# Will this change to a Trainium2 kernel pass its check?

The kernel runs 3 model parts in a row (unet, mamba780, pythia1b) on the 8 cores of one Trainium2 chip. It is written with Tile and Bass and kept as a source tree under src/, which a build step joins into one file. The check builds it, runs it in the instruction-level simulator with the race detector on, and compares the outputs with a reference. The source before the change passes.

## The change

~~~diff
--- a/src/mamba/gate.py
+++ b/src/mamba/gate.py
@@ -1,8 +1,12 @@
 from src.common.kernel import ACT, ALU, BF
 from src.mamba.config import MINE
-def silu(k, c, bank):
+def copy_z(k, c, bank):
     k.act.wait_ge(k.sem("mj.pe"), 9 - c)
-    k.act.activation(k.sb["sz"][:, c], bank[:, 0:MINE], ACT.Silu, scale=k.sb["rst"][:, c : c + 1]).then_inc(k.sem("mg.ac"), 1)
+    k.act.wait_ge(k.sem("mn.pool"), 1)
+    k.act.activation(k.sb["sz"][:, c], bank[:, 0:MINE], ACT.Identity, scale=k.sb["rst"][:, c : c + 1]).then_inc(k.sem("mg.z"), 1)
+def silu(k, c):
+    k.act.wait_ge(k.sem("mg.z"), 3 - c)
+    k.act.activation(k.sb["sz"][:, c], k.sb["sz"][:, c], ACT.Silu).then_inc(k.sem("mg.ac"), 1)
 def gate(k, c, bank):
     s, v, a = k.sb, k.dve, k.act
     v.wait_ge(k.sem("ms.pe"), 10 - 2 * c)
--- a/src/mamba/plan.py
+++ b/src/mamba/plan.py
@@ -25,8 +25,7 @@
     ("dx", (P, 18), F32), ("dl", (P, 18), F32), ("dt", (P, 18), F32), ("da", (P, 18), F32), ("na", (P, 6), F32), ("nrl", (P, 18), F32),
     ("tot", (P, 18), F32), ("er", (P, 18), F32), ("de", (P, 18), F32), ("et", (P, 18), F32), ("ssq", (P, 3), F32),
     ("ssg", (P, 8, 3), F32), ("rs", (P, 3), F32), ("rs24", (24, 1), F32), ("selx", (P, 4, OUT_B), F32)])
-EARLY = UNET_LOADS
-FIRST = EARLY + 1
+FIRST = UNET_LOADS
 L_Z, L_ZX, L_U, L_UX, L_BC, L_BCX, L_DT, L_DTX, L_O = range(FIRST, FIRST + 9)
 LOADS = FIRST + 9
 def _rows(dst, src):
--- a/src/pythia/plan.py
+++ b/src/pythia/plan.py
@@ -1,6 +1,7 @@
 from src.common.arena import pack
 from src.common.kernel import BF, F32, P
-from src.mamba.plan import EARLY, LOADS as MAMBA_LOADS
+from src.mamba.plan import LOADS as MAMBA_LOADS
+from src.unet.plan import EARLY
 from src.pythia.config import CHUNKS, HEAD, NROWS, OWN, TOK, UP
 PLAN = pack("PK", 0, [("kT", (P, 2, TOK, 128), BF), ("pwq", (P, CHUNKS, HEAD), BF), ("pwk", (P, CHUNKS, HEAD), BF), ("pwv", (P, CHUNKS, HEAD), BF),
                       ("vp", (P, TOK, HEAD), BF)])
@@ -17,7 +18,7 @@
 PLAN += pack("MA", 7680, [("rv", (P, 8, 2 * TOK), F32), ("y2row", (TOK, 2048), BF), ("po", (P, CHUNKS, TOK), F32), ("ysl", (P, 2, TOK), F32),
                           ("y2s", (TOK, HEAD), BF), ("lnst", (TOK, 24), F32), ("lnmv", (TOK, 2), F32), ("lnr", (TOK, 1), F32), ("smx", (TOK, 4), F32)])
 L_KP = EARLY
-L_Q, L_K, L_V, L_VP, L_UP0, L_UP1, L_PO, L_DN0, L_DN1 = range(MAMBA_LOADS, MAMBA_LOADS + 9)
+L_K, L_Q, L_V, L_VP, L_UP0, L_UP1, L_PO, L_DN0, L_DN1 = range(MAMBA_LOADS, MAMBA_LOADS + 9)
 def _thirds(dst, src, cuts):
     return [(dst[:, a:b], src[:, a:b]) for a, b in zip(cuts, cuts[1:])]
 def _rows(x):
--- a/src/schedule.py
+++ b/src/schedule.py
@@ -17,39 +17,41 @@
     load.vectors(k)
     k.act.wait_ge(arrival(k, 0, "B"), 16)
     prep.dmas(k)
-    p_prep.dmas(k)
     conv.convolve1(k)
     after_gather(k, 0)
-    stream.issue(k, unet.L_C2, weights[unet.L_C2 : unet.L_KS])
+    stream.issue(k, unet.L_C2, weights[unet.L_C2 : unet.EARLY])
+    stream.issue(k, pythia.L_KP, pythia.early(k))
     conv.block2(k)
     prep.columns(k, k.ps[7])
     prep.diagonals(k)
-    k.pe.wait_ge(k.sem("un.h"), 2)
-    p_prep.columns(k, k.ps[1])
     after_gather(k, 1)
-    stream.issue(k, unet.L_KS, weights[unet.L_KS :])
-    stream.issue(k, pythia.L_KP, pythia.early(k))
+    stream.issue(k, unet.L_KS, weights[unet.EARLY :])
+    inputs = mamba.loads(k)
+    stream.issue(k, mamba.L_Z, inputs[0:2])
     conv.convolve2(k)
     conv.block3(k)
-    k.pe.wait_ge(k.sem("pp.dv"), 1)
-    p_prep.keys(k, (k.ps[0], k.ps[1]))
-    k.pe.wait_ge(k.sem("pk.ac"), 6)
+    p_prep.dmas(k)
     after_gather(k, 2)
-    stream.issue(k, mamba.FIRST, mamba.loads(k))
+    stream.issue(k, mamba.L_U, inputs[2:])
     stream.issue(k, mamba.L_O, mamba.output_loads(k))
+    stream.issue(k, pythia.L_K, pythia.resident(k, "k"))
     attention.run(k)
     conv.send(k, 3, "gB", 256)
     prep.gains(k)
     prep.repeats(k)
+    k.pe.wait_ge(k.sem("un.h"), 8)
+    p_prep.columns(k, k.ps[5])
+    p_prep.keys(k, (k.ps[0], k.ps[1]))
     after_gather(k, 3)
     stream.issue(k, pythia.L_Q, pythia.resident(k, "q"))
     output.project(k)
 def mamba_layer(k, y0):
     b = k.ps
     after_gather(k, 4)
-    stream.issue(k, pythia.L_K, pythia.resident(k, "kvp"))
+    stream.issue(k, pythia.L_V, pythia.resident(k, "vp"))
     stream.issue(k, pythia.L_UP0, pythia.up(k, 0))
     stream.issue(k, pythia.L_UP1, pythia.up(k, 1))
+    k.pe.wait_ge(k.sem("pk.ac"), 6)
     output.turn_rows(k)
     norm.squares(k)
     proj.begin(k)
@@ -66,34 +68,43 @@
     decay.cumulate(k, b[0])
     for x in range(2):
         m_conv.scale(k, x)
-    for g, m in ((0, 1), (1, 2)):
-        decay.fades(k, g, (b[7], b[0])[g % 2])
+    for m in (1, 2):
         proj.channels(k, b[3 + m], 384 + 128 * m)
+    decay.fades(k, 0, b[7])
+    proj.gate(k, b[6], 2, "mn.dv", 2)
+    gate.copy_z(k, 2, b[6])
     for x in (3, 4):
         m_conv.scale(k, x)
-    for g, tiles in ((2, (0, 1)), (3, (2,)), (4, (3, 4))):
-        decay.fades(k, g, (b[7], b[0])[g % 2])
-        for x in tiles:
-            m_conv.taps(k, x)
+    decay.fades(k, 1, b[0])
+    m_conv.taps(k, 0)
+    m_conv.taps(k, 1)
+    proj.gate(k, b[6], 1, "mg.z", 1)
+    decay.fades(k, 2, b[7])
+    gate.copy_z(k, 1, b[6])
+    m_conv.taps(k, 2)
+    decay.fades(k, 3, b[0])
+    proj.gate(k, b[6], 0, "mg.z", 2)
+    gate.copy_z(k, 0, b[6])
+    decay.fades(k, 4, b[7])
+    m_conv.taps(k, 3)
+    m_conv.taps(k, 4)
     load_table(k, SILU)
     for x in range(5):
         m_conv.activate(k, x)
-    proj.gate(k, b[6], 2, "mn.dv", 2)
+    m_output.residual24(k, b[0])
+    k.pe.wait_ge(k.sem("mg.z"), 3)
+    m_output.residual(k, b[6])
+    k.sp.wait_ge(k.sem("mo.xp"), 1)
+    k.sp.wait_ge(k.sem("mj.pe"), 9)
+    weights = pythia.last(k)
+    stream.issue(k, pythia.L_PO, weights[0:2])
     ssd.link(k, b[7])
     ssd.turn(k)
-    proj.gate(k, b[1], 1, "mc.ac", 1)
-    m_output.residual24(k, b[0])
-    m_output.residual(k, b[3])
-    weights = pythia.last(k)
     ssd.values(k)
-    proj.gate(k, b[2], 0, "mc.ac", 2)
-    k.sp.wait_ge(k.sem("mo.xp"), 1)
-    k.sp.wait_ge(k.sem("mj.pe"), 9)
-    stream.issue(k, pythia.L_PO, weights[0:2])
-    gate.silu(k, 2, b[6])
+    gate.silu(k, 2)
     ssd.states(k, b[7], b[0])
-    for i, bank in ((1, b[1]), (0, b[2])):
-        gate.silu(k, i, bank)
+    for c in (1, 0):
+        gate.silu(k, c)
     ssd.inside(k, 2, b[4])
     ssd.carried(k, 2, b[7])
     gate.gate(k, 2, b[4])
@@ -102,23 +113,23 @@
     ssd.inside(k, 0, b[3])
     gate.turn(k, 2, b[6])
     ssd.carried_dve(k, 1, b[0])
+    on_rank0_wait(k, "un.rows", got)
     gate.send24(k)
     for c, bank, out in ((1, b[5], b[1]), (0, b[3], b[2])):
         gate.gate(k, c, bank)
         gate.turn(k, c, out)
     k.pe.wait_ge(k.sem("mg.out"), 1)
     m_output.last24(k, b[4])
+    p_prep.gains(k)
+    k.sp.wait_ge(k.sem("un.own"), 16)
     m_output.hand_over(k)
-    p_prep.gains(k)
-    k.pool.wait_ge(k.sem("mo.r"), 32)
-    gate.send(k)
-    k.sp.wait_ge(k.sem("mo.r"), 32)
-    stream.issue(k, pythia.L_DN1, weights[2:])
-    k.sp.wait_ge(k.sem("un.own"), 16)
-    on_rank0_wait(k, "un.rows", got)
 def pythia_layer(k, y1):
     b = k.ps
     load_table(k, EXP)
+    k.pool.wait_ge(k.sem("mo.r"), 32)
+    gate.send(k)
+    k.sp.wait_ge(k.sem("mg.r"), 32)
+    stream.issue(k, pythia.L_DN1, pythia.last(k)[2:])
     p_output.begin(k)
     p_norm.statistics(k)
     p_norm.turn(k, "xh", b[3], "pn.dv", 7)
--- a/src/unet/output.py
+++ b/src/unet/output.py
@@ -5,12 +5,17 @@
 from src.unet.plan import L_O
 def project(k):
     pe, v, s, o, y, g, vec = k.pe, k.dve, k.sb, k.sem("un.o"), k.sem("un.y"), k.sb["gB"], k.sb["vec"]
-    for piece, value in (("A", 32), ("F", 64), ("B", 32)):
-        pe.wait_ge(arrival(k, 3, piece), value)
+    def part(chunks, a, b, first, last):
+        for ch in chunks:
+            mm = pe.matmul(k.ps[2][:, a:b], s["wo"][:, ch, 0:128], g[:, ch, COL + a : COL + b], start=(first and ch == 0), stop=(last and ch == 7), skip_group_check=True)
+        return mm
     pe.wait_ge(ring(k, L_O), TURN * (L_O // RING + 1))
-    for ch in range(CHUNKS):
-        mm = pe.matmul(k.ps[2][:], s["wo"][:, ch, 0:128], g[:, ch, COL : COL + 512], start=(ch == 0), stop=(ch == 9))
-    mm.then_inc(o, 1)
+    pe.wait_ge(arrival(k, 3, "A"), 32)
+    part(range(8), 0, 256, True, False)
+    pe.wait_ge(arrival(k, 3, "F"), 64)
+    part((8, 9), 0, 512, False, False)
+    pe.wait_ge(arrival(k, 3, "B"), 32)
+    part(range(8), 256, 512, False, True).then_inc(o, 1)
     for ch in range(CHUNKS):
         for j in range(4):
             at = COL + 128 * j
--- a/src/unet/plan.py
+++ b/src/unet/plan.py
@@ -53,8 +53,8 @@
     ("ptc", (P, 4, 512), BF, "MA", 12288),
     ("yT", (P, CHUNKS, 384), BF, "YT", 0),
 ]
-L_C1, L_C2, L_Q, L_QS, L_K, L_KS, L_V, L_VS, L_O = 0, 3, 6, 7, 8, 9, 10, 11, 12
-LOADS = 13
+L_C1, L_C2, L_Q, L_QS, L_K, EARLY, L_KS, L_V, L_VS, L_O = 0, 3, 6, 7, 8, 9, 10, 11, 12, 13
+LOADS = 14
 def _rows(dst, src):
     by = src.rearrange("(r q) n -> r q n", q=160)
     return [(dst[:, 0:8], src.rearrange("(r q) n -> q r n", q=160)[0:128])] + [(dst[:, 8 + h], by[:, 128 + h : 160 : 2]) for h in range(2)]
@@ -71,6 +71,6 @@
     last = w["o"].rearrange("(k q) n -> k q n", q=320)[:, 128:192].rearrange("k (x h) n -> k x (h n)", h=2)
     wo = s["wo"]
     out.append([(wo[:, 0:8:2], by[0:128]), (wo[:, 1:8:2], by[192:320]), (wo[:, 8:10].rearrange("p h n -> p (h n)"), last)])
-    assert len(out) == LOADS
+    assert len(out) == LOADS - 1
     return out
 
~~~

## Review

The diff adds gate.copy_z and moves proj.gate, decay.fades, m_output.residual and stream.issue groups inside src/schedule.py. In which order does mamba_layer issue them today, which banks does each call take, and what stands before and after the moved calls?

~~~text
$ cat -n src/schedule.py | sed -n '46,125p'
46	    output.project(k)
47	def mamba_layer(k, y0):
48	    b = k.ps
49	    after_gather(k, 4)
50	    stream.issue(k, pythia.L_K, pythia.resident(k, "kvp"))
51	    stream.issue(k, pythia.L_UP0, pythia.up(k, 0))
52	    stream.issue(k, pythia.L_UP1, pythia.up(k, 1))
53	    output.turn_rows(k)
54	    norm.squares(k)
55	    proj.begin(k)
56	    got = output.send_rows(k, y0)
57	    proj.dt(k, b[0])
58	    proj.channels(k, b[3], 384)
59	    norm.sums(k, b[7])
60	    for x in range(2):
61	        proj.channels(k, b[1 + x], 768 + 128 * x)
62	    norm.spread(k, b[6])
63	    decay.steps(k, b[0])
64	    m_conv.pad(k)
65	    m_conv.scale(k, 2)
66	    decay.cumulate(k, b[0])
67	    for x in range(2):
68	        m_conv.scale(k, x)
69	    for g, m in ((0, 1), (1, 2)):
70	        decay.fades(k, g, (b[7], b[0])[g % 2])
71	        proj.channels(k, b[3 + m], 384 + 128 * m)
72	    for x in (3, 4):
73	        m_conv.scale(k, x)
74	    for g, tiles in ((2, (0, 1)), (3, (2,)), (4, (3, 4))):
75	        decay.fades(k, g, (b[7], b[0])[g % 2])
76	        for x in tiles:
77	            m_conv.taps(k, x)
78	    load_table(k, SILU)
79	    for x in range(5):
80	        m_conv.activate(k, x)
81	    proj.gate(k, b[6], 2, "mn.dv", 2)
82	    ssd.link(k, b[7])
83	    ssd.turn(k)
84	    proj.gate(k, b[1], 1, "mc.ac", 1)
85	    m_output.residual24(k, b[0])
86	    m_output.residual(k, b[3])
87	    weights = pythia.last(k)
88	    ssd.values(k)
89	    proj.gate(k, b[2], 0, "mc.ac", 2)
90	    k.sp.wait_ge(k.sem("mo.xp"), 1)
91	    k.sp.wait_ge(k.sem("mj.pe"), 9)
92	    stream.issue(k, pythia.L_PO, weights[0:2])
93	    gate.silu(k, 2, b[6])
94	    ssd.states(k, b[7], b[0])
95	    for i, bank in ((1, b[1]), (0, b[2])):
96	        gate.silu(k, i, bank)
97	    ssd.inside(k, 2, b[4])
98	    ssd.carried(k, 2, b[7])
99	    gate.gate(k, 2, b[4])
100	    ssd.inside(k, 1, b[5])
101	    ssd.carried_pe(k, 1, b[0])
102	    ssd.inside(k, 0, b[3])
103	    gate.turn(k, 2, b[6])
104	    ssd.carried_dve(k, 1, b[0])
105	    gate.send24(k)
106	    for c, bank, out in ((1, b[5], b[1]), (0, b[3], b[2])):
107	        gate.gate(k, c, bank)
108	        gate.turn(k, c, out)
109	    k.pe.wait_ge(k.sem("mg.out"), 1)
110	    m_output.last24(k, b[4])
111	    m_output.hand_over(k)
112	    p_prep.gains(k)
113	    k.pool.wait_ge(k.sem("mo.r"), 32)
114	    gate.send(k)
115	    k.sp.wait_ge(k.sem("mo.r"), 32)
116	    stream.issue(k, pythia.L_DN1, weights[2:])
117	    k.sp.wait_ge(k.sem("un.own"), 16)
118	    on_rank0_wait(k, "un.rows", got)
119	def pythia_layer(k, y1):
120	    b = k.ps
121	    load_table(k, EXP)
122	    p_output.begin(k)
123	    p_norm.statistics(k)
124	    p_norm.turn(k, "xh", b[3], "pn.dv", 7)
125	    p_norm.affine(k, 0, "ha", b[3])
~~~

The printed order puts residual24 on b[0] and residual on b[3] after ssd.turn; the change puts them before ssd.link, residual on b[6], with decay.fades alternating b[7] and b[0] ahead. Which lines define and wait inside decay under src/mamba?

~~~text
$ grep -rnE '^def |wait_ge|then_inc|matmul\(|transpose\(|sem_clear|activation\(' src/mamba/decay.py
2:def blocks(ap):
4:def steps(k, bank):
6:    a.wait_ge(k.sem("mp.dv"), 5)
7:    a.activation(s["na"][:], s["b18"][:, 6:12], ACT.Exp).then_inc(ac, 1)
8:    v.wait_ge(k.sem("mj.pe"), 1)
9:    v.wait_ge(k.sem("mn.pool"), 1)
10:    v.tensor_tensor(blocks(s["dx"][:]), blocks(bank[:, 0:18]), s["rst"][:].unsqueeze(2).to_broadcast([128, 3, 6]), ALU.mult).then_inc(dv, 1)
11:    v.wait_ge(dv, 1)
12:    v.tensor_tensor(blocks(s["dx"][:]), blocks(s["dx"][:]), s["b18"][:, 0:6].unsqueeze(1).to_broadcast([128, 3, 6]), ALU.add).then_inc(dv, 1)
13:    a.wait_ge(dv, 2)
14:    a.activation(s["dl"][:], s["dx"][:], ACT.Abs).then_inc(ac, 1)
15:    a.wait_ge(ac, 2)
16:    a.activation(s["dl"][:], s["dl"][:], ACT.Exp, scale=-1.0).then_inc(ac, 1)
17:    a.wait_ge(ac, 3)
18:    a.activation(s["dl"][:], s["dl"][:], ACT.Ln, bias=1.0).then_inc(ac, 1)
19:    v.wait_ge(ac, 4)
20:    v.scalar_tensor_tensor(s["dt"][:], s["dx"][:], 0.0, s["dl"][:], ALU.max, ALU.add).then_inc(dv, 1)
21:    v.wait_ge(dv, 3)
23:    v.scalar_tensor_tensor(blocks(s["da"][:]), blocks(s["dt"][:]), -1.0, na, ALU.mult, ALU.mult).then_inc(dv, 1)
24:    v.wait_ge(dv, 4)
25:    v.tensor_copy(s["dah"][:], s["da"][:]).then_inc(dv, 1)
26:    v.wait_ge(dv, 5)
27:    v.tensor_tensor(s["dal"][:], s["da"][:], s["dah"][:], ALU.subtract).then_inc(dv, 1)
28:def cumulate(k, bank):
30:    pe.wait_ge(dv, 4)
31:    pe.matmul(bank[:, 0:18], s["tri"][:], s["da"][:])
32:    pe.matmul(bank[:, 18:36], s["ones_f"][:], s["da"][:]).then_inc(k.sem("md.pe"), 1)
33:    v.wait_ge(k.sem("md.pe"), 1)
34:    v.tensor_scalar(s["nrl"][:], bank[:, 0:18], -1.0, None, ALU.mult).then_inc(dv, 1)
35:    v.tensor_copy(s["tot"][:], bank[:, 18:36]).then_inc(dv, 1)
36:    v.wait_ge(dv, 8)
37:    v.tensor_tensor(s["de"][:], s["tot"][:], s["nrl"][:], ALU.add).then_inc(dv, 1)
38:    a.wait_ge(dv, 9)
39:    a.activation(s["er"][:], s["nrl"][:], ACT.Exp, scale=-1.0).then_inc(ac, 1)
40:    a.activation(s["de"][:], s["de"][:], ACT.Exp).then_inc(ac, 1)
41:    a.activation(s["et"][:], s["tot"][:], ACT.Exp).then_inc(ac, 1)
42:def fades(k, g, bank):
46:        pe.wait_ge(k.sem("md.dv"), 9)
48:        pe.wait_ge(fa, 4 * (g - 1))
49:    pe.matmul(bank[:, 0 : 128 * n], s["eye_bf"][:], s["mask4"][:, 0 : 128 * n], start=True, stop=False)
(44 lines in all)
~~~

The change moves m_output.residual24 and m_output.residual ahead of ssd.link and gives residual bank b[6], which held the z gate. What do these functions read, write and wait for on each engine?

~~~text
$ cat -n src/mamba/output.py | sed -n '1,60p'
1	from src.common.exchange import to_rank0
2	from src.common.kernel import ALU, AXIS, BF
3	from src.common.stream import RING, TURN, ring
4	from src.mamba.config import EPS, INNER, OUT, OUT_A, OUT_B
5	from src.mamba.plan import L_O
6	PICK = (0, 1, 8, 9)
7	def residual(k, bank):
8	    s, pe = k.sb, k.pe
9	    for c in range(3):
10	        for i, ch in enumerate(PICK):
11	            mm = pe.matmul(bank[:, OUT_B * c : OUT_B * c + OUT_B], s["yT"][:, ch, 128 * c : 128 * c + 128], s["sel"][:, i], start=(i == 0), stop=(i == 3))
12	    mm.then_inc(k.sem("mo.xp"), 1)
13	    k.dve.wait_ge(k.sem("mo.xp"), 1)
14	    k.dve.tensor_copy(s["xb"][:].rearrange("p c n -> p (c n)"), bank[:, 0 : 3 * OUT_B]).then_inc(k.sem("mo.x"), 1)
15	def residual24(k, bank):
16	    s, pe, b, eye = k.sb, k.pe, bank[:].bitcast(BF), k.sb["eye_bf"]
17	    pe.transpose(b[0:24, 0:128], s["x0"][:, 360:384], eye[:])
18	    pe.transpose(b[0:24, 128:160], s["x1"][64:96, 104:128], eye[64:96, 64:96])
19	    for i, ch in enumerate(PICK):
20	        mm = pe.matmul(bank[0:24, 128 : 128 + OUT_B], s["yT"][:, ch, 360:384], s["sel"][:, i], start=(i == 0), stop=(i == 3))
21	    mm.then_inc(k.sem("mo.pe24"), 1)
22	    v = k.dve
23	    v.wait_ge(k.sem("mo.pe24"), 1)
24	    v.tensor_copy(s["x24"][:, 0:OUT_A], b[0:24, 0:OUT_A])
25	    v.tensor_copy(s["x24"][:, OUT_A:OUT], bank[0:24, 128 : 128 + OUT_B]).then_inc(k.sem("mo.dv24"), 1)
26	def scale(k, out, sums, dv, value, pool):
27	    v = k.dve
28	    v.tensor_reduce(out, sums, AXIS.X, ALU.add).then_inc(dv, 1)
29	    v.wait_ge(dv, value - 1)
30	    v.tensor_scalar(out, out, 1.0 / INNER, EPS, ALU.mult, ALU.add).then_inc(dv, 1)
31	    k.pool.wait_ge(dv, value)
32	    k.pool.tensor_tensor(out, out, k.sb["neghalf"][0 : out.shape[0], 0:1], ALU.pow).then_inc(pool, 1)
33	def last24(k, bank):
34	    s, pe, v = k.sb, k.pe, k.dve
35	    pe.wait_ge(ring(k, L_O), TURN * (L_O // RING + 1))
36	    pe.wait_ge(k.sem("mg.r24"), 32)
37	    for kk in range(24):
38	        mm = pe.matmul(bank[0:24, 0:OUT], s["G24"][:, kk], s["wom"][:, kk], start=(kk == 0), stop=(kk == 23))
39	    mm.then_inc(k.sem("mo.pe24"), 1)
40	    v.wait_ge(k.sem("mg.r24"), 32)
41	    scale(k, s["rs24"][:], s["ssg24"][:], k.sem("mo.dv24"), 3, k.sem("mo.pool24"))
42	    v.wait_ge(k.sem("mo.pool24"), 1)
43	    v.wait_ge(k.sem("mo.pe24"), 2)
44	    v.scalar_tensor_tensor(s["y24"][:], bank[0:24, 0:OUT], s["rs24"][:], s["x24"][:], ALU.mult, ALU.add).then_inc(k.sem("mo.dv24"), 1)
45	def hand_over(k):
46	    p, x, y = k.pool, k.sb["xrow"], k.sb["y24"]
47	    p.wait_ge(k.sem("mo.dv24"), 4)
48	    how = dict(remote_sem=k.sem("mo.r"), local_sem=k.sem("mg.l"), repeat="R p c -> S p (R c)")
49	    p.remote_dma_broadcast_einops(x[:, 0 : 8 * OUT_A], y[:, 0:OUT_A], **how)
50	    p.remote_dma_broadcast_einops(x[:, 8 * OUT_A :], y[:, OUT_A:OUT], **how)
51	def block_scale(k, c):
52	    k.dve.wait_ge(k.sem("mg.r"), 32)
53	    scale(k, k.sb["rs"][:, c : c + 1], k.sb["ssg"][:, :, c], k.sem("mo.dv"), 6 - 2 * c, k.sem("mo.pool"))
54	def project(k, c, bank):
55	    s, pe = k.sb, k.pe
56	    pe.wait_ge(k.sem("mg.r"), 32)
57	    for kk in range(24):
58	        mm = pe.matmul(bank[:, 0:OUT], s["G"][:, kk, 128 * c : 128 * c + 128], s["wom"][:, kk], start=(kk == 0), stop=(kk == 23))
59	    mm.then_inc(k.sem("mo.pe"), 1)
60	def evacuate(k, c, bank):
~~~

m_output.residual24 (src/mamba/output.py lines 15 to 21) has no PE wait before its transposes into the bank, and residual (lines 7 to 12) has none either, so whatever stands ahead on PE must order them. In decay.fades, which engine reads the bank, what counts does it raise, and which fa value does group 4 wait for?

~~~text
$ cat -n src/mamba/decay.py | sed -n '28,66p'
28	def cumulate(k, bank):
29	    s, pe, v, a, dv, ac = k.sb, k.pe, k.dve, k.act, k.sem("md.dv"), k.sem("md.ac")
30	    pe.wait_ge(dv, 4)
31	    pe.matmul(bank[:, 0:18], s["tri"][:], s["da"][:])
32	    pe.matmul(bank[:, 18:36], s["ones_f"][:], s["da"][:]).then_inc(k.sem("md.pe"), 1)
33	    v.wait_ge(k.sem("md.pe"), 1)
34	    v.tensor_scalar(s["nrl"][:], bank[:, 0:18], -1.0, None, ALU.mult).then_inc(dv, 1)
35	    v.tensor_copy(s["tot"][:], bank[:, 18:36]).then_inc(dv, 1)
36	    v.wait_ge(dv, 8)
37	    v.tensor_tensor(s["de"][:], s["tot"][:], s["nrl"][:], ALU.add).then_inc(dv, 1)
38	    a.wait_ge(dv, 9)
39	    a.activation(s["er"][:], s["nrl"][:], ACT.Exp, scale=-1.0).then_inc(ac, 1)
40	    a.activation(s["de"][:], s["de"][:], ACT.Exp).then_inc(ac, 1)
41	    a.activation(s["et"][:], s["tot"][:], ACT.Exp).then_inc(ac, 1)
42	def fades(k, g, bank):
43	    s, pe, a, fp, fa = k.sb, k.pe, k.act, k.sem("mf.pe"), k.sem("mf.ac")
44	    n = 4 if g < 4 else 2
45	    if g == 0:
46	        pe.wait_ge(k.sem("md.dv"), 9)
47	    elif g >= 2:
48	        pe.wait_ge(fa, 4 * (g - 1))
49	    pe.matmul(bank[:, 0 : 128 * n], s["eye_bf"][:], s["mask4"][:, 0 : 128 * n], start=True, stop=False)
50	    for i in range(n):
51	        q = 4 * g + i
52	        for term in ("dah", "dal"):
53	            mm = pe.matmul(bank[:, 128 * i : 128 * i + 128], s[term][:, q : q + 1].to_broadcast([128, 128]), s["tri_bf"][:], start=False,
54	                           stop=(i == n - 1 and term == "dal"))
55	    mm.then_inc(fp, 1)
56	    a.wait_ge(fp, g + 1)
57	    for i in range(n):
58	        q = 4 * g + i
59	        a.activation(s["E"][:, q], bank[:, 128 * i : 128 * i + 128], ACT.Exp, bias=s["nrl"][:, q : q + 1]).then_inc(fa, 1)
~~~

The old order put ssd.link and ssd.turn between decay.fades and residual24 on b[0]; the new order leaves residual24 behind fades, taps, load_table and activate. Which PE waits in ssd.link and ssd.turn ordered the old residual24 after the last reader of b[0], and which mc.ac values do they take?

~~~text
$ cat -n src/mamba/ssd.py | sed -n '1,60p'
1	from src.common.kernel import ALU, BF
2	from src.mamba.config import HEAD, HEADS, MINE
3	def heads(ap):
4	    return ap.rearrange("p (h e) -> p h e", h=HEADS)
5	def over(col, c, n):
6	    return col[:, HEADS * c : HEADS * c + HEADS].unsqueeze(2).to_broadcast([128, HEADS, n])
7	def link(k, bank):
8	    s, pe, a, v = k.sb, k.pe, k.act, k.dve
9	    pe.wait_ge(k.sem("mc.ac"), 2)
10	    for c in range(3):
11	        t = slice(128 * c, 128 * c + 128)
12	        mm = pe.matmul(bank[:, t], s["putT"][:, t], s["getT"][:, t])
13	    mm.then_inc(k.sem("ms.pe"), 1)
14	    a.wait_ge(k.sem("ms.pe"), 1)
15	    a.copy(s["link"][:], bank[:, 0:384]).then_inc(k.sem("ms.ac"), 1)
16	    v.wait_ge(k.sem("ms.ac"), 1)
17	    for c in range(3):
18	        v.wait_ge(k.sem("mf.ac"), 6 * c + 6)
19	        e = s["E"][:, 6 * c : 6 * c + 6]
20	        v.tensor_tensor(e, e, s["link"][:, 128 * c : 128 * c + 128].unsqueeze(1).to_broadcast([128, HEADS, 128]), ALU.mult).then_inc(k.sem("ms.dv"), 1)
21	def turn(k):
22	    s, pe, sp = k.sb, k.pe, k.sem("ms.pe")
23	    b4, b5, eye = k.ps[4][:].bitcast(BF), k.ps[5][:].bitcast(BF), s["eye_bf"]
24	    pe.wait_ge(k.sem("mc.ac"), 5)
25	    for c in range(3):
26	        for m in range(3):
27	            dst = (b4[:, 512 * c : 512 * c + 384] if c < 2 else b5[:, 0:384])[:, 128 * m : 128 * m + 128]
28	            mm = pe.transpose(dst, s["valT"][:, m, 128 * c : 128 * c + 128], eye[:])
29	        if c == 1:
30	            mm.then_inc(sp, 1)
31	    for c in range(2):
32	        mm = pe.transpose(b5[:, 512 + 128 * c : 640 + 128 * c], s["putT"][:, 128 * c : 128 * c + 128], eye[:])
33	    mm.then_inc(sp, 1)
34	def values(k):
35	    s, v, a, sp, dv = k.sb, k.dve, k.act, k.sem("ms.pe"), k.sem("ms.dv")
36	    b4, b5 = k.ps[4][:].bitcast(BF), k.ps[5][:].bitcast(BF)
37	    a.wait_ge(sp, 3)
38	    a.copy(s["put2"][:].rearrange("p c n -> p (c n)"), b5[:, 512:768]).then_inc(k.sem("ms.ac"), 1)
39	    v.wait_ge(sp, 2)
40	    for c in range(2):
41	        v.tensor_tensor(heads(s["vald"][:, c]), heads(b4[:, 512 * c : 512 * c + 384]), over(s["dt"], c, HEAD), ALU.mult).then_inc(dv, 1)
42	    v.wait_ge(k.sem("md.ac"), 7)
43	    for c in range(2):
44	        v.wait_ge(dv, 4 + c)
45	        v.tensor_tensor(heads(s["vald2"][:, c]), heads(s["vald"][:, c]), over(s["de"], c, HEAD), ALU.mult).then_inc(dv, 1)
46	    v.wait_ge(k.sem("ms.ac"), 2)
47	    v.tensor_tensor(heads(s["vald"][:, 2]), heads(b5[:, 0:384]), over(s["dt"], 2, HEAD), ALU.mult).then_inc(dv, 1)
48	def states(k, bank1, bank2):
49	    s, pe, v, sp, dv = k.sb, k.pe, k.dve, k.sem("ms.pe"), k.sem("ms.dv")
50	    pe.wait_ge(dv, 7)
51	    pe.wait_ge(k.sem("ms.ac"), 2)
52	    for c, bank in enumerate((bank1, bank2)):
53	        pe.matmul(bank[:, 0:MINE], s["put2"][:, c], s["vald2"][:, c]).then_inc(sp, 1)
54	    v.wait_ge(sp, 4)
55	    v.tensor_copy(s["S1"][:], bank1[:, 0:MINE]).then_inc(dv, 1)
56	    v.tensor_tensor(heads(s["Rb"][:]), heads(bank1[:, 0:MINE]), over(s["et"], 1, HEAD), ALU.mult).then_inc(dv, 1)
57	    v.wait_ge(sp, 5)
58	    v.wait_ge(dv, 10)
59	    v.tensor_tensor(s["S2"][:], s["Rb"][:], bank2[:, 0:MINE], ALU.add).then_inc(dv, 1)
60	def inside(k, c, bank):
~~~

fades 3 is given b[0] and fades 4 b[7] in both orders, and residual24 follows on b[0]. Between fades 4 and residual24 the new order holds m_conv.taps, load_table and m_conv.activate. Which engines do taps and activate run on, and does either hold a PE wait?

~~~text
$ grep -rnE '^def |wait_ge|then_inc|k\.pe|k\.pool|k\.act|matmul|s, ' src/mamba/conv.py
5:def pad(k):
6:    k.dve.memset(k.sb["uS"][:, :, 0:LEFT], 0.0).then_inc(k.sem("mc.dv"), 1)
7:def scale(k, x):
9:    v.wait_ge(k.sem("mn.dv"), 2)
10:    v.wait_ge(k.sem("mj.pe"), 2 + PLACE[x])
11:    v.tensor_tensor(k.sb["uS"][:, x, LEFT : LEFT + 384], k.ps[1 + x][:, 0:384], k.sb["Rb"][:], ALU.mult).then_inc(k.sem("mc.dv"), 1)
12:def taps(k, x):
13:    pe, s = k.pe, k.sb
14:    pe.wait_ge(k.sem("mc.dv"), 2 + PLACE[x])
17:        mm = pe.matmul(k.ps[1 + x][:, 0:384], s["dg"][:, 4 * TAPS[x] + j], s["uS"][:, x, at : at + 384], start=(j == 0), stop=(j == 3))
18:    mm.then_inc(k.sem("mc.pe"), 1)
19:def activate(k, x):
20:    a, s = k.act, k.sb
22:    a.wait_ge(k.sem("mc.pe"), 1 + x)
23:    a.activation(out, k.ps[1 + x][:, 0:384], ACT.Silu).then_inc(k.sem("mc.ac"), 1)
~~~

Taps run on PE and wait for mc.dv (conv.py line 14); activate waits on ACT. fades 4 waits for fa 12 only, while ACT's b[0] reads of group 3 raise fa 13 to 16; old link waited for mc.ac 2. The hazards to weigh are a b[0] race, the mg.z and mj.pe counts, the early weight loads and the PSUM start flags. What do proj.gate and other lines wait for?

~~~text
$ grep -rnE 'mf\.ac|mg\.z|mj\.pe|mn\.dv|def gate|pe\.wait_ge\(k\.sem\(sem|md\.ac|mc\.ac|PLACE =|pe\.wait_ge\(k\.sem\([a-z]+\)' src
src/mamba/proj.py:14:    mm.then_inc(k.sem("mj.pe"), 1)
src/mamba/proj.py:18:    mm.then_inc(k.sem("mj.pe"), 1)
src/mamba/proj.py:19:def gate(k, bank, i, sem, value):
src/mamba/proj.py:20:    k.pe.wait_ge(k.sem(sem), value)
src/mamba/proj.py:23:    mm.then_inc(k.sem("mj.pe"), 1)
src/mamba/norm.py:16:    s, pe, v, tp, dv = k.sb, k.pe, k.dve, k.sem("mn.pe"), k.sem("mn.dv")
src/mamba/norm.py:18:        pe.wait_ge(k.sem(name), len(chunks))
src/mamba/norm.py:34:    k.dve.tensor_copy(s["Rb"][:], bank[:, 0:384]).then_inc(k.sem("mn.dv"), 1)
src/mamba/decay.py:5:    s, v, a, dv, ac = k.sb, k.dve, k.act, k.sem("md.dv"), k.sem("md.ac")
src/mamba/decay.py:8:    v.wait_ge(k.sem("mj.pe"), 1)
src/mamba/decay.py:29:    s, pe, v, a, dv, ac = k.sb, k.pe, k.dve, k.act, k.sem("md.dv"), k.sem("md.ac")
src/mamba/decay.py:43:    s, pe, a, fp, fa = k.sb, k.pe, k.act, k.sem("mf.pe"), k.sem("mf.ac")
src/mamba/gate.py:4:    k.act.wait_ge(k.sem("mj.pe"), 9 - c)
src/mamba/gate.py:6:def gate(k, c, bank):
src/mamba/conv.py:4:PLACE = (1, 2, 0, 3, 4)
src/mamba/conv.py:9:    v.wait_ge(k.sem("mn.dv"), 2)
src/mamba/conv.py:10:    v.wait_ge(k.sem("mj.pe"), 2 + PLACE[x])
src/mamba/conv.py:23:    a.activation(out, k.ps[1 + x][:, 0:384], ACT.Silu).then_inc(k.sem("mc.ac"), 1)
src/mamba/ssd.py:9:    pe.wait_ge(k.sem("mc.ac"), 2)
src/mamba/ssd.py:18:        v.wait_ge(k.sem("mf.ac"), 6 * c + 6)
src/mamba/ssd.py:24:    pe.wait_ge(k.sem("mc.ac"), 5)
src/mamba/ssd.py:42:    v.wait_ge(k.sem("md.ac"), 7)
src/pythia/norm.py:19:    k.pe.wait_ge(k.sem(sem), value)
src/schedule.py:81:    proj.gate(k, b[6], 2, "mn.dv", 2)
src/schedule.py:84:    proj.gate(k, b[1], 1, "mc.ac", 1)
src/schedule.py:89:    proj.gate(k, b[2], 0, "mc.ac", 2)
src/schedule.py:91:    k.sp.wait_ge(k.sem("mj.pe"), 9)
~~~

No printed PE wait on mf.ac other than fades itself stands ahead of the new residual24; proj.gate waits only on the named count (proj.py line 20), and mg.z 2 comes from copy_z 1, ahead of group 3 on ACT. Can the moved stream.issue groups break the ring order, judging by src/common/stream.py?

~~~text
$ cat -n src/common/stream.py | sed -n '1,50p'
1	RING = 8
2	TURN = 48
3	def ring(k, i):
4	    return k.sem(f"w{i % RING}")
5	def issue(k, first, loads):
6	    for i, parts in enumerate(loads, first):
7	        assert len(parts) == 3
8	        if i >= RING:
9	            k.sp.wait_ge(ring(k, i), TURN * (i // RING))
10	        for dst, src in parts:
11	            k.sp.dma_start(out=dst, in_=src).then_inc(ring(k, i), 16)
~~~

The load_table call stands between fades 4 and residual24 (schedule.py lines 75 to 85), and proj.gate's waits are printed. Which lines define load_table and after_gather, and which hold the pythia prep waits?

~~~text
$ grep -rnE 'def load_table|def after_gather|load_table\(|pk\.ac|pp\.dv|un\.h"|pe\.wait_ge\(k\.sem\("un|def resident|def early|race' src
src/mamba/proj.py:8:    k.pe.wait_ge(k.sem("un.y"), 4)
src/pythia/plan.py:25:def early(k):
src/pythia/plan.py:28:def resident(k, names):
src/pythia/attention.py:10:    pe.wait_ge(k.sem("pk.ac"), 6)
src/pythia/prep.py:16:    s, pe, v, dv = k.sb, k.pe, k.dve, k.sem("pp.dv")
src/pythia/prep.py:30:    s, pe, a, kp, ka = k.sb, k.pe, k.act, k.sem("pk.pe"), k.sem("pk.ac")
src/schedule.py:8:def after_gather(k, n):
src/schedule.py:27:    k.pe.wait_ge(k.sem("un.h"), 2)
src/schedule.py:34:    k.pe.wait_ge(k.sem("pp.dv"), 1)
src/schedule.py:36:    k.pe.wait_ge(k.sem("pk.ac"), 6)
src/schedule.py:78:    load_table(k, SILU)
src/schedule.py:121:    load_table(k, EXP)
src/schedule.py:136:    load_table(k, GELU)
src/common/tables.py:2:def load_table(k, name):
src/unet/conv.py:32:    s, a, h = k.sb, k.act, k.sem("un.h")
src/unet/conv.py:40:    k.pool.wait_ge(k.sem("un.h"), 2 * n + 2)
src/unet/conv.py:70:    v.wait_ge(k.sem("un.h"), 2)
src/unet/attention.py:12:        pe.wait_ge(k.sem("un.qa"), 1)
src/unet/attention.py:13:        pe.wait_ge(k.sem("un.qd"), 1)
src/unet/attention.py:15:        pe.wait_ge(k.sem("un.qa"), 2)
src/unet/attention.py:16:        pe.wait_ge(k.sem("un.qd"), 2)
src/unet/attention.py:18:        pe.wait_ge(k.sem("un.mx"), 2 * t - 2)
src/unet/attention.py:20:        pe.wait_ge(k.sem("un.ex"), 1)
src/unet/attention.py:35:    k.pe.wait_ge(k.sem("un.mx"), value)
src/unet/attention.py:47:        pe.wait_ge(k.sem("un.qa"), 2)
src/unet/attention.py:48:        pe.wait_ge(k.sem("un.qd"), 2)
src/unet/attention.py:50:        pe.wait_ge(k.sem("un.qd"), 3)
src/unet/attention.py:77:    k.pe.wait_ge(k.sem("un.ex"), 2 * rt + 3 if rt < 3 else 10)
src/unet/attention.py:79:        k.pe.wait_ge(k.sem("un.mx"), 12)
src/unet/attention.py:88:    k.pe.wait_ge(k.sem("un.ex"), 14)
src/unet/attention.py:106:    v.tensor_tensor(s[h][:], mixed, s[rec][:], ALU.mult).then_inc(k.sem("un.h"), 1)
src/unet/attention.py:108:    load_table(k, EXP_LN)
src/unet/load.py:18:    load_table(k, SILU)
~~~

Those lines did not show a body of load_table, only that it takes a name (src/common/tables.py line 2); stream.issue waits on SP per ring slot, and groups still rise in index. The diff moves p_prep.dmas behind conv.block3, and columns and keys behind a PE wait for un.h 8. What do they wait for, and can they block PE?

~~~text
$ cat -n src/pythia/prep.py | sed -n '1,50p'
1	from src.common.kernel import ACT, ALU, BF
2	from src.common.stream import RING, TURN, ring
3	from src.pythia.config import CHUNKS, COS, NROWS, ROT, ROWS, SCALE, SIN, TOK
4	from src.pythia.plan import L_KP
5	NVEC = len(ROWS) + 4
6	def dmas(k):
7	    s, ld, ins = k.sb, k.sem("pp.ld"), k.ins
8	    at = 0
9	    for name, n in ROWS:
10	        k.act.dma_start(out=s["prow"][at : at + n, :], in_=ins[f"pythia1b_{name}"].rearrange("(k p) -> k p", p=128)).then_inc(ld, 16)
11	        at += n
12	    for row, name in ((COS, "cos"), (SIN, "sin")):
13	        for half in (0, ROT):
14	            k.act.dma_start(out=s["prow"][row : row + 1, half : half + ROT], in_=ins[f"pythia1b_{name}"]).then_inc(ld, 16)
15	def columns(k, bank):
16	    s, pe, v, dv = k.sb, k.pe, k.dve, k.sem("pp.dv")
17	    b, eye, rot = bank[:].bitcast(BF), s["eye"], s["rot"]
18	    pe.wait_ge(k.sem("pp.ld"), 16 * NVEC)
19	    pe.transpose(b[:, 0:NROWS], s["prow"][:], s["eye_bf"][0:NROWS, 0:NROWS]).then_inc(k.sem("pp.pe"), 1)
20	    v.wait_ge(k.sem("pp.pe"), 1)
21	    v.tensor_copy(s["pcol"][:], b[:, 0:NROWS]).then_inc(dv, 1)
22	    cos, sin = s["pcol"][:, COS : COS + 1], s["pcol"][:, SIN : SIN + 1]
23	    v.wait_ge(dv, 1)
24	    v.tensor_scalar(sin[32:64], sin[32:64], -1.0, None, ALU.mult).then_inc(dv, 1)
25	    v.tensor_scalar(rot[:], eye[0:64, 0:64], cos[0:64], None, ALU.mult).then_inc(dv, 1)
26	    v.wait_ge(dv, 3)
27	    v.scalar_tensor_tensor(rot[:, 0:32], eye[0:64, 32:64], sin[0:64], rot[:, 0:32], ALU.mult, ALU.add).then_inc(dv, 1)
28	    v.scalar_tensor_tensor(rot[:, 32:64], eye[0:64, 0:32], sin[0:64], rot[:, 32:64], ALU.mult, ALU.add).then_inc(dv, 1)
29	def keys(k, banks):
30	    s, pe, a, kp, ka = k.sb, k.pe, k.act, k.sem("pk.pe"), k.sem("pk.ac")
31	    pe.wait_ge(ring(k, L_KP), TURN * (L_KP // RING + 1))
32	    for g in range(6):
33	        m, b0, bank = g // 3, 8 * (g % 3), banks[g % 2][:].bitcast(BF)
34	        if g >= 2:
35	            pe.wait_ge(ka, g - 1)
36	        for i in range(8):
37	            mm = pe.transpose(bank[:, 128 * i : 128 * i + 128], s["kp"][:, b0 + i, 128 * m : 128 * m + 128], s["eye_bf"][:])
38	        mm.then_inc(kp, 1)
39	        a.wait_ge(kp, g + 1)
40	        a.activation(s["kT"][:, m, b0 : b0 + 8].rearrange("p b s -> p (b s)"), bank, ACT.Copy, scale=SCALE).then_inc(ka, 1)
41	def gains(k):
42	    for i in range(4):
43	        src = k.sb["pcol"][:, CHUNKS * i : CHUNKS * i + CHUNKS].unsqueeze(2).to_broadcast([128, CHUNKS, TOK])
44	        k.dve.tensor_copy(k.sb["pgain"][:, i], src).then_inc(k.sem("pg.dv"), 1)
~~~

Columns waits on PE for pp.ld, keys for ring L_KP and its own ka, so those lines show no cycle with later PE work; the arenas of kp and prow stay open. Does load_table, which stands between fades 4 and residual24, make PE wait for ACT?

~~~text
$ cat -n src/common/tables.py | sed -n '1,20p'
1	SILU, EXP_LN, EXP, GELU = "silu_and_others", "natural_log_exp_and_others", "exp_and_others", "gelu_apprx_tanh_and_others"
2	def load_table(k, name):
3	    k.act.preload_act_table_set(name)
~~~

The b[0] overlap needs PE running past ACT. The diff's output.project also accumulates chunks 8 and 9 into columns 256 to 512 with start off. What do the docs say of the start flag on PSUM not yet written in the group?

~~~text
$ grep -rnE 'start=|start flag|accumulat|race detector|happens.before' docs
(library or docs, not printed)
~~~

src/common/tables.py line 3 answers the table question: load_table makes one call, on k.act, and holds no PE wait. The docs lines were not printed, so the output.project start flags stay open, as do the arenas of early loads. Does the check report the unordered b[0] access?

## Verdict

1. The change moves m_output.residual24 on b[0] ahead of ssd.link and ssd.turn; fades 3 keeps b[0] and fades 4 keeps b[7].
2. In fades 3, ACT reads b[0] columns 0 to 511 with four Exp activations that raise mf.ac to 13..16 (decay.py 57-59). residual24 writes rows 0 to 23 of the same bank on PE with no wait of its own (output.py 15-20).
3. Before, PE passed ssd.link's wait for mc.ac 2 (ssd.py 9) and ssd.turn's wait for mc.ac 5 (line 24). Those increments come from ACT activations issued behind fades, so b[0] had been read.
4. Now PE passes, after the fades 3 matmuls, mg.z 2 (copy_z 1, ahead of the fades 3 activations on ACT), mf.ac 4*(4-1)=12 in fades 4 (groups 0 to 2), and mc.dv in taps 3 and 4, raised by DVE scales that wait for mn.dv and mj.pe. load_table acts on ACT. The mg.z 3 wait, which would cover mf.ac 16, stands behind residual24.
5. Closed: mj.pe 7, 8, 9 match gates 2, 1, 0; ring indices still rise; p_prep.columns and keys show no wait on later PE work.
6. Open: start flags in output.project, arenas of early loads. Both weigh less than step 4, where PE can overwrite b[0] while ACT reads it: data race.

Forecast: data race.

## The check

~~~text
tile_stack_unet_mamba780_pythia1b.py: 34 modules, 1696 lines
E   concourse.bass_interp.WorkerRaceCondition: Worker process crashed during simulation: 1 (exit code 1), 2 (exit code 1), 3 (exit code 1), 4 (exit code 1), 5 (exit code 1), 6 (exit code 1), 7 (exit code 1), 8 (exit code 1)
E   Worker 1 raised bass_rust.PsumBankConflict: PSUM bank conflict (core 0): PE WRITE(bank0) and the earlier Activation READ(bank0) both use PSUM bank 0, partitions 0-31, and nothing orders them: the earlier instruction is Activation instruction #113 and engine PE is only synchronized with Activation instructions through #109. Two engines may not access one 2048-byte PSUM bank within the same 32-partition quadrant at the same time, reads included and whether or not their bytes overlap (here partitions 0-127 on Activation and 0-23 on PE): the bank is one single-ported RAM per partition and the hardware does not arbitrate. On trn2 the NEFF runs to completion and NRT reports TRAINIUM_NC_ERROR_TYPE_PSUM_COLLISION (NRT_EXEC_COMPLETED_WITH_ERR, code 1004), a colliding read can return corrupted data and a colliding Activation or DVE write is mostly dropped; measured for every pairing of a PE write, an Activation read or write and a DVE read or write in one block, clean across quadrants and across banks. Order the two with a semaphore wait, or put them on different banks. (neuron-cc's schedu
E   Prior Instruction I-2134 : ACT Activation out=[dt.bfloat16@timed_kernel/E_155_set+1920:[[2304, 128], [1, 128]]] in=[dt.float32@bank0_set+384:[[512, 128], [1, 128]], dt.float32@timed_kernel/nrl_197_set+15:[[18, 128], [1, 1]], 1, 0] func=ActivationFunctionType.Exp  update:S[mf_ac]++1 layer=timed_kernel
E   Current Instruction I-2179 :  PE Matmult out=[dt.bfloat16@bank0_set:[[1024, 24], [1, 128]]] in=[dt.bfloat16@timed_kernel/eye_bf_97_set:[[128, 128], [1, 128]], dt.bfloat16@timed_kernel/x0_108_set+360:[[512, 128], [1, 24]]] start_tensor_calc=True stop_tensor_calc=True is_transpose=True tile_size=(128, 32) tile_position=(0, 0)  layer=timed_kernel
E   Prior READ AP: PhysicalAccessPattern(ap=[[512, 128], [1, 128]], offset=384, dtype=dt.float32, dynamic_ap_info=None, memref='bank0', memsetref='bank0_set', shape_register=None, bass_ap=None)
E   Current WRITE AP: PhysicalAccessPattern(ap=[[1024, 24], [1, 128]], offset=0, dtype=dt.bfloat16, dynamic_ap_info=None, memref='bank0', memsetref='bank0_set', shape_register=None, bass_ap=None)
E   Prior Instruction Traceback:
E     File "test_sim_stack_unet_mamba780_pythia1b.py", line 1161, in test_tile_stack_unet_mamba780_pythia1b
E       _rtest()
E     File "test_sim_stack_unet_mamba780_pythia1b.py", line 867, in test_tile_stack_unet_mamba780_pythia1b
E       _ret = tile_stack_unet_mamba780_pythia1b_kernel(tc, ins, outs)
E     File "src/main.py:9, in tile_stack_unet_mamba780_pythia1b_kernel
E       schedule__run(common_kernel__Kernel(tc, ins, outs))
E     File "src/schedule.py:178, in schedule__run
E       schedule__mamba_layer(k, y0)
E     File "src/schedule.py:85, in schedule__mamba_layer
E       mamba_decay__fades(k, 3, b[0])
E     File "src/mamba/decay.py:59, in mamba_decay__fades
E       a.activation(s["E"][:, q], bank[:, 128 * i : 128 * i + 128], common_kernel__ACT.Exp, bias=s["nrl"][:, q : q + 1]).then_inc(fa, 1)
E   Current Instruction Traceback:
E     File "test_sim_stack_unet_mamba780_pythia1b.py", line 1161, in test_tile_stack_unet_mamba780_pythia1b
E       _rtest()
E     File "test_sim_stack_unet_mamba780_pythia1b.py", line 867, in test_tile_stack_unet_mamba780_pythia1b
E       _ret = tile_stack_unet_mamba780_pythia1b_kernel(tc, ins, outs)
E     File "src/main.py:9, in tile_stack_unet_mamba780_pythia1b_kernel
E       schedule__run(common_kernel__Kernel(tc, ins, outs))
E     File "src/schedule.py:178, in schedule__run
E       schedule__mamba_layer(k, y0)
E     File "src/schedule.py:94, in schedule__mamba_layer
E       mamba_output__residual24(k, b[0])
E     File "src/mamba/output.py:17, in mamba_output__residual24
E       pe.transpose(b[0:24, 0:128], s["x0"][:, 360:384], eye[:])
E   (The other workers' errors are in this exception's `raised`, and on stderr.)
1 failed
~~~

## Finding the cause

The check answers yes: PE's transpose at output.py line 17 met ACT's read of bank 0 at decay.py line 59, with PE synchronized with ACT only through instruction 109. Moving the mg.z 3 wait ahead would order it. What does the PSUM page say about which columns a start clears, for the open question on output.project?

~~~text
$ grep -rnE 'has_written|start=' docs/trainium-docs/memories/02-psum.md
(library or docs, not printed)
~~~

The failing pair is settled by the message. Which lines of src/schedule.py now stand around residual24 and the mg.z waits?

~~~text
$ grep -rnE 'residual|mg\.z|decay\.fades|copy_z|ssd\.link' src/schedule.py
73:    decay.fades(k, 0, b[7])
75:    gate.copy_z(k, 2, b[6])
78:    decay.fades(k, 1, b[0])
81:    proj.gate(k, b[6], 1, "mg.z", 1)
82:    decay.fades(k, 2, b[7])
83:    gate.copy_z(k, 1, b[6])
85:    decay.fades(k, 3, b[0])
86:    proj.gate(k, b[6], 0, "mg.z", 2)
87:    gate.copy_z(k, 0, b[6])
88:    decay.fades(k, 4, b[7])
94:    m_output.residual24(k, b[0])
95:    k.pe.wait_ge(k.sem("mg.z"), 3)
96:    m_output.residual(k, b[6])
101:    ssd.link(k, b[7])
150:    p_norm.residual(k, b[4])
~~~

The PSUM page answers that one start clears the has_written bits (not the data) of the whole bank on the quadrants written, so chunk 0's start also covers columns 256 to 512 in output.project; the schedule lines show residual24 one line above the mg.z 3 wait. Does placing that wait ahead of residual24 order the bank 0 accesses and let the check pass?

The message names a PE write of bank 0 by the transpose at src/mamba/output.py line 17 and an earlier ACT read of bank 0 at src/mamba/decay.py line 59, called for group 3 at src/schedule.py line 85. PE has waited for mg.z 2 and for mf.ac 12, both reached on ACT before the four activations of group 3, which raise mf.ac to 16. The change moved residual24 to src/schedule.py line 94, ahead of ssd.link and ssd.turn, whose mc.ac waits had ordered it. The PE wait for mg.z 3 on line 95 follows copy_z 0 (line 87), which ACT runs after group 3, but it stands one line too late.

~~~diff
--- a/src/schedule.py
+++ b/src/schedule.py
@@ -91,8 +91,8 @@
     load_table(k, SILU)
     for x in range(5):
         m_conv.activate(k, x)
+    k.pe.wait_ge(k.sem("mg.z"), 3)
     m_output.residual24(k, b[0])
-    k.pe.wait_ge(k.sem("mg.z"), 3)
     m_output.residual(k, b[6])
     k.sp.wait_ge(k.sem("mo.xp"), 1)
     k.sp.wait_ge(k.sem("mj.pe"), 9)
~~~

The bank 0 conflict should be gone, since PE now passes mg.z 3, raised by copy_z 0 behind group 3 on ACT, before the transpose. The check likely passes; the arenas of the earlier loads were not read, so a later race there remains possible.

~~~text
tile_stack_unet_mamba780_pythia1b.py: 34 modules, 1696 lines
Relative error of output 0 in the simulator: 2.764e-03
Relative error of output 1 in the simulator: 4.613e-03
Relative error of output 2 in the simulator: 5.408e-03
1 passed
~~~

The fix was run again with one part left out at a time (lines of the changed kernel):
- src/schedule.py:94: needed; without it: E   concourse.bass_interp.WorkerRaceCondition: Worker process crashed during simulation: 1 (exit code 1), 2 (exit code 1), 3 (exit code 1), 4 (exit code 1), 5 (exit code 1), 6 (exit code 1), 7 (exit c
- src/schedule.py:95: not needed, the check passes without it.

What is left of the fix, which passes:

~~~diff
--- a/src/schedule.py
+++ b/src/schedule.py
@@ -91,6 +91,7 @@
     load_table(k, SILU)
     for x in range(5):
         m_conv.activate(k, x)
+    k.pe.wait_ge(k.sem("mg.z"), 3)
     m_output.residual24(k, b[0])
     k.pe.wait_ge(k.sem("mg.z"), 3)
     m_output.residual(k, b[6])
~~~

## Why

The change moved m_output.residual24 on b[0] ahead of ssd.link and ssd.turn in src/schedule.py. That function has no PE wait before its first transpose (src/mamba/output.py line 17). By then PE had waited for mg.z 2 and mf.ac 12, both reached on ACT before the four group 3 activations that read b[0] (src/mamba/decay.py line 59). The changed kernel failed with PsumBankConflict on bank 0, naming those two lines. With the PE wait for mg.z 3, raised by copy_z 0 behind group 3 on ACT, placed ahead of residual24, the check passed; without that added line it failed with WorkerRaceCondition. In these runs, residual24's write to b[0] held behind an ACT count raised after the group 3 reads (mc.ac before the change, mg.z 3 after the fix), and failed behind ACT counts raised before them.

Read before the verdict: src/schedule.py:46-125, src/mamba/output.py:1-60, src/mamba/decay.py:28-66, src/mamba/ssd.py:1-60, src/common/stream.py:1-50, src/pythia/prep.py:1-50, src/common/tables.py:1-20.
